# Will this change to a Trainium2 kernel pass its check?

The kernel runs 3 model parts in a row (glmedge, zamba, falcon3) on the 8 cores of one Trainium2 chip. It is written with Tile and Bass and kept as a source tree under src/, which a build step joins into one file. The check builds it, runs it in the instruction-level simulator with the race detector on, and compares the outputs with a reference. The source before the change passes.

## The change

~~~diff
--- a/src/glmedge/finish.py
+++ b/src/glmedge/finish.py
@@ -8,7 +8,7 @@
         g.all_x2 = k.arena.tile(X2, [P, TILES, OWN], BF16, "x2")
     x2 = g.x2[i] = g.all_x2[:, i, :]
     k.nc.vector.tensor_tensor(x2, total, g.x1[i][:], ALU.add)
-    yield (1500, 1500, 3500)[i]
+    yield (1500, 5000, 2500)[i]
     send_turned(k, i, x2, k.vectors.own("g_a_zamba"))
     if i == TILES - 1:
         yield k.exchange.left(("b", i)) + 3000
--- a/src/zamba/chain.py
+++ b/src/zamba/chain.py
@@ -1,13 +1,15 @@
 from src.zamba.conv import convolve_states, convolve_values
-from src.zamba.decay import fades, step_sizes
+from src.zamba.decay import begin_steps, fades, step_sizes
 from src.zamba.link import links
 from src.zamba.mix import mix, values_by_token
 from src.zamba.out import turn_gated
 def decays_and_links(k, z, i):
     while i and i - 1 not in z.gated:
         yield 300
+    begin_steps(k, z, i)
+    yield 2500
     steps = step_sizes(k, z, i)
-    yield 4500
+    yield 2500
     fades(k, z, i, steps)
     yield 1000
     convolve_states(k, z, i)
--- a/src/zamba/decay.py
+++ b/src/zamba/decay.py
@@ -1,20 +1,21 @@
 from src.common.types import ACT, ALU, BF16, F32, P
 from src.zamba.config import HEADS
 from src.zamba.plan import DECAYS, FADE, STEPS
-def step_sizes(k, z, i):
+def begin_steps(k, z, i):
     nc = k.nc
-    x, e, dt = z.small(0, "dt_x"), z.small(1, "dt_e"), z.small(2 + i % 2, "dt")
+    x, e = z.x[i], z.e[i] = z.small(0, "dt_x"), z.small(1, "dt_e")
     nc.vector.scalar_tensor_tensor(x[:], z.steps[i], z.factor[i][:], z.bias, ALU.mult, ALU.add)
     nc.scalar.activation(e[:], x[:], ACT.Abs)
     k.tables.exp(e[:], e[:], scale=-1.0)
     k.tables.log(e[:], e[:], bias=1.0)
-    nc.vector.scalar_tensor_tensor(dt[:], x[:], 0.0, e[:], ALU.max, ALU.add)
-    log = z.small(4, "log_decay", BF16)
+def step_sizes(k, z, i):
+    nc = k.nc
+    dt, log = z.dt[i], z.log[i] = z.small(2 + i % 2, "dt"), z.small(4, "log_decay", BF16)
+    nc.vector.scalar_tensor_tensor(dt[:], z.x[i][:], 0.0, z.e[i][:], ALU.max, ALU.add)
     nc.vector.tensor_tensor(log[:], dt[:], z.rate, ALU.mult)
     steps = k.arena.tile(STEPS, [P, HEADS, P], BF16, "steps", i)
     later = k.consts.upto[:].unsqueeze(1).to_broadcast([P, HEADS, P])
     nc.vector.tensor_tensor(steps[:], later, log[:].unsqueeze(2).to_broadcast([P, HEADS, P]), ALU.mult)
-    z.dt[i], z.log[i] = dt, log
     return steps
 def fades(k, z, i, steps):
     nc, c = k.nc, k.consts
--- a/src/zamba/finish.py
+++ b/src/zamba/finish.py
@@ -6,9 +6,10 @@
 def finish(k, z, i, x2):
     nc = k.nc
     yield k.exchange.left(("a", i)) + (0, 3000, 0)[i] + 1500
+    factor = z.end_factor(i)
+    rstd_of_parts(k, factor[:], sums(k.exchange.a[i][:]), ALL_CHANNELS, EPS)
+    yield 1500
     total = add_parts(k, k.exchange.a[i][:])
-    factor = z.stat(3)
-    rstd_of_parts(k, factor[:], sums(k.exchange.a[i][:]), ALL_CHANNELS, EPS)
     if i == 0:
         z.all_x3 = k.arena.tile(X3, [P, TILES, OWN], BF16, "x3")
     x3 = z.x3[i] = z.all_x3[:, i, :]
--- a/src/zamba/inproj.py
+++ b/src/zamba/inproj.py
@@ -7,6 +7,7 @@
     nc = k.nc
     factor = z.factor[i] = z.stat(i)
     rstd_of_parts(k, factor[:], sums(k.exchange.b[i][:]), WIDTH, EPS)
+    yield 2500
     diagonal = k.arena.tile(DIAGONAL, [P, 2, P], BF16, "diagonal", i)
     nc.vector.tensor_scalar_mul(diagonal[:, 0, :], k.consts.ident[:], factor[:])
     nc.vector.scalar_tensor_tensor(diagonal[:, 1, :], k.consts.ident[:], factor[:], diagonal[:, 0, :], ALU.mult, ALU.subtract)
--- a/src/zamba/plan.py
+++ b/src/zamba/plan.py
@@ -4,7 +4,7 @@
 from src.common.types import ALU, BF16, F32, KT, P, TILES, TOKENS, WIDTH
 from src.zamba.config import ALL_CHANNELS, CHANNELS, GROUPS, HEADS, NAME, STATE, TAPS
 WZ, WVAL, WBC, WDT, WO = Place("zin", 0), Place("zin", 16384), Place("zin", 32768), Place("zin", 36864), Place("qkv", 0)
-SKIP = Place("const", 3936)
+SKIP, FACTORS = Place("const", 3936), Place("const", 4064, 32, TILES)
 U, INTER, TAPS_D, SKIP_D = (Place("temp_b", at) for at in (0, 3872, 14592, 19712))
 VAL_T, GATED = Place("temp_b", 4896), Place("temp_b", 4896)
 PUT, GET = Place("temp_b", 5920, 256, TILES), Place("temp_b", 6688)
@@ -17,12 +17,14 @@
     def __init__(self, k):
         self.k, self.w = k, k.of(NAME)
         self.put, self.get, self.decayed, self.factor, self.silu_z, self.dt, self.log = {}, {}, {}, {}, {}, {}, {}
-        self.fade, self.decays, self.cross, self.row, self.steps, self.u_bank, self.val_t, self.gated, self.mix_t = {}, {}, {}, {}, {}, {}, {}, {}, {}
+        self.fade, self.decays, self.cross, self.row, self.x, self.e, self.steps, self.u_bank, self.val_t, self.gated, self.mix_t = ({} for _ in range(11))
         self.x3 = {}
     def small(self, n, name, dtype=F32):
         return self.k.arena.tile(SMALL, [P, HEADS], dtype, name, n)
     def stat(self, n):
         return self.k.arena.tile(STATS, [P, 1], F32, "zstat", n)
+    def end_factor(self, i):
+        return self.k.arena.tile(FACTORS, [P, 1], F32, "end_factor", i)
     def parts(self, rank):
         group = rank // 2 * STATE
         starts = (rank * CHANNELS, ALL_CHANNELS + group, ALL_CHANNELS + GROUPS * STATE + group)
~~~

## Review

The change adds a FACTORS place at const 4064 and splits step_sizes in two. Hazards named: FACTORS at const 4064 to 4160 over another tenant; dt_x and dt_e held across a yield; engine order. Which Places lie in const or temp_b?

~~~text
$ grep -rnE 'Place\("(const|temp_b)"|\("const"|"const"' src
src/common/arena.py:13:    "const": 4288,
src/common/consts.py:4:AT = {name: Place("const", 256 * i) for i, name in enumerate(("ident", "upto", "after", "ones", "hide"))}
src/common/consts.py:5:EPSILONS = Place("const", 256 * len(AT))
src/common/vectors.py:4:RAW, TURNED, ROW, SPREAD = Place("const", 1344), Place("const", 1600), Place("const", 1728), Place("const", 2304)
src/common/vectors.py:5:PAIRS_RAW, PAIRS = Place("const", 4160), Place("const", 4192)
src/zamba/plan.py:7:SKIP = Place("const", 3936)
src/zamba/plan.py:8:U, INTER, TAPS_D, SKIP_D = (Place("temp_b", at) for at in (0, 3872, 14592, 19712))
src/zamba/plan.py:9:VAL_T, GATED = Place("temp_b", 4896), Place("temp_b", 4896)
src/zamba/plan.py:10:PUT, GET = Place("temp_b", 5920, 256, TILES), Place("temp_b", 6688)
src/zamba/plan.py:11:VAL_DT, MIX_T, DECAYED = Place("temp_b", 6944), Place("temp_b", 6944), Place("temp_b", 7968, 1024, 2)
src/zamba/plan.py:12:STEPS, FADE, CROSS = Place("temp_b", 10016), Place("temp_b", 10016), Place("temp_b", 12064)
src/zamba/plan.py:13:FACTOR_ROW, DIAGONAL, DECAYS = Place("temp_b", 12832, 512, 2), Place("temp_b", 13856), Place("temp_b", 14368)
src/zamba/plan.py:14:SILU_Z, SMALL, STATS = Place("temp_b", 20736, 1024, 2), Place("temp_b", 22784, 32, 5), Place("temp_b", 14464, 32, 4)
src/glmedge/plan.py:9:COS, SIN, GAIN, GAIN_RAW = (Place("const", at) for at in (3456, 3648, 3840, 3904))
src/glmedge/plan.py:10:STATS, FACTORS = Place("temp_b", 14080, 32, 16), Place("const", 4064, 32, TILES)
src/glmedge/plan.py:11:QK, TURNED_QK, BY_COS, BY_SIN = (Place("temp_b", at) for at in (0, 1536, 2304, 3072))
src/glmedge/plan.py:12:V, K_T, Q_T = Place("temp_b", 3840, 256, TILES), Place("temp_b", 4608), Place("temp_b", 5376, 512, 2)
src/glmedge/plan.py:13:PROBS, PROBS_T, MIXED = Place("temp_b", 6400, 1536, 2), Place("temp_b", 9472, 1536, 2), Place("temp_b", 12544, 512, TILES)
src/falcon3/plan.py:7:SEL, SEL_X, BY_ROW = Place("const", 3968), Place("const", 4000), Place("const", 4224)
src/falcon3/plan.py:8:KEYS = Place("temp_b", 0, 2048, 4), Place("temp_a", 0, 2048, 4)
~~~

The Places show glmedge/plan.py line 10 also puts FACTORS at const 4064, 32 bytes by TILES, exactly the bytes of the new zamba FACTORS; falcon3 SEL_X starts at const 4000. Where are FACTORS and the factors used across src?

~~~text
$ grep -rnE 'FACTORS|SEL_X|\bSEL\b|factor|BY_ROW|\.stat\(|\.small\(' src
src/schedule.py:46:    first, second = Side(mlp.factor(k, g, 0)), Side(mlp.factor(k, g, 1))
src/schedule.py:60:            loom.until(lambda: i + 1 in g.factor_m, *sides)
src/schedule.py:75:            factor = Side(mlp.factor(k, g, 2))
src/schedule.py:76:            sides.append(factor)
src/schedule.py:86:    yield from inproj.factors(k, z, i)
src/zamba/mix.py:5:def scaled(k, out, values, factors, on=None):
src/zamba/mix.py:7:    (on or k.nc.vector).tensor_tensor(by_head(out), by_head(values), factors.unsqueeze(2).to_broadcast([P, HEADS, HEAD]), ALU.mult)
src/zamba/inproj.py:6:def factors(k, z, i):
src/zamba/inproj.py:8:    factor = z.factor[i] = z.stat(i)
src/zamba/inproj.py:9:    rstd_of_parts(k, factor[:], sums(k.exchange.b[i][:]), WIDTH, EPS)
src/zamba/inproj.py:11:    nc.vector.tensor_scalar_mul(diagonal[:, 0, :], k.consts.ident[:], factor[:])
src/zamba/inproj.py:12:    nc.vector.scalar_tensor_tensor(diagonal[:, 1, :], k.consts.ident[:], factor[:], diagonal[:, 0, :], ALU.mult, ALU.subtract)
src/zamba/inproj.py:14:    bank = k.arena.single("factor_row")
src/zamba/inproj.py:17:    z.row[i] = k.arena.tile(FACTOR_ROW, [P, P], F32, "factor_row", i)
src/zamba/inproj.py:53:    k.tables.silu(z.silu_z[i][:], bank[:, :CHANNELS], scale=z.factor[i][:])
src/zamba/decay.py:6:    x, e, dt = z.small(0, "dt_x"), z.small(1, "dt_e"), z.small(2 + i % 2, "dt")
src/zamba/decay.py:7:    nc.vector.scalar_tensor_tensor(x[:], z.steps[i], z.factor[i][:], z.bias, ALU.mult, ALU.add)
src/zamba/decay.py:12:    log = z.small(4, "log_decay", BF16)
src/zamba/plan.py:19:        self.put, self.get, self.decayed, self.factor, self.silu_z, self.dt, self.log = {}, {}, {}, {}, {}, {}, {}
src/zamba/finish.py:10:    factor = z.stat(3)
src/zamba/finish.py:11:    rstd_of_parts(k, factor[:], sums(k.exchange.a[i][:]), ALL_CHANNELS, EPS)
src/zamba/finish.py:15:    nc.vector.scalar_tensor_tensor(x3, total, factor[:], x2, ALU.mult, ALU.add)
src/zamba/out.py:9:    gated, square = z.gated[i], z.stat(3)
src/glmedge/prologue.py:8:        factor(k, g, i)
src/glmedge/prologue.py:24:        factor(k, g, i)
src/glmedge/prologue.py:25:def factor(k, g, i):
src/glmedge/prologue.py:26:    total = g.factor[i] = g.stat(i)
src/glmedge/mlp.py:8:from src.glmedge.plan import FACTORS, HID, HID_T, SILU
src/glmedge/mlp.py:11:def factor(k, g, i):
src/glmedge/mlp.py:13:    g.factor_m[i] = g.stat(i, place=FACTORS)
src/glmedge/mlp.py:14:    rstd_of_parts(k, g.factor_m[i][:], sums(k.exchange.b[i][:]), WIDTH, EPS)
src/glmedge/mlp.py:16:    nc, pipe, factor = k.nc, k.pipe, g.factor_m[i]
src/glmedge/mlp.py:24:            pipe.act(lambda: nc.scalar.activation(silu[half][:], gate[:, :HALF], ACT.Silu, scale=factor[:]))
src/glmedge/mlp.py:26:            pipe.dve(lambda: nc.vector.scalar_tensor_tensor(out, up[:, :HALF], factor[:], silu[half][:], ALU.mult, ALU.mult), after_act=count)
src/glmedge/mlp.py:27:        finished = [factor, *(t for half in halves for t in (*banks[half], silu[half], g.hid[i, half]))]
src/glmedge/plan.py:10:STATS, FACTORS = Place("temp_b", 14080, 32, 16), Place("const", 4064, 32, TILES)
src/glmedge/plan.py:28:        self.v, self.x1, self.factor, self.factor_m, self.qk, self.hid, self.hid_t = {}, {}, {}, {}, {}, {}, {}
src/glmedge/attention.py:15:    softmax(k, probs[:, :, :seen], scores[:, :, :seen], g.stat(4 + i, 4), SCALE)
src/glmedge/qkv.py:13:    nc.scalar.activation(g.qk[i][:], bank[:, :384], ACT.Copy, scale=g.factor[i][:])
src/glmedge/qkv.py:15:    nc.vector.tensor_scalar_mul(g.v[i][:], bank[:, 384:512], g.factor[i][:])
(47 lines in all)
~~~

The grep shows glmedge/mlp.py line 13 allocates FACTORS for each tile. What do finished and the zamba part after line 80 of src/schedule.py run, and in which order?

~~~text
$ cat -n src/schedule.py | sed -n '80,130p'
80	def finished(k, g, z, i):
81	    end = glmedge_finish.finish(k, g, i)
82	    while i not in g.x2:
83	        yield next(end)
84	    after = next(end, 0)
85	    yield k.exchange.left(("b", i)) + (4000, 9000, 5000)[i]
86	    yield from inproj.factors(k, z, i)
87	    if after:
88	        yield 1000
89	        yield from end
90	def zamba_part(k, g, z, f, sides):
91	    loom = k.loom
92	    turned = Side(keys.turn_keys(k, f, 1))
93	    ends, before = [turned], None
94	    def first_output():
95	        yield from zamba_finish.finish(k, z, 0, g.x2[0])
96	        yield 3000
97	        while not turned.done:
98	            yield 500
99	        falcon3_rope.spread_zero(k, f)
100	        yield from falcon3_chain.decode(k, f, z.x3[0])
101	    for i in range(3):
102	        rest = sides + ends
103	        if i:
104	            loom.until(lambda: i in z.row, *rest)
105	            loom.weave(inproj.project_steps_and_states(k, z, i), before, *rest)
106	        first = Side(chain.decays_and_links(k, z, i))
107	        if i:
108	            loom.weave(inproj.project_values(k, z, i, (0, 1)), before, first, *rest)
109	            loom.until(lambda: before.done, before, first, *rest)
110	            k.stream.need("out")
111	            loom.weave(out.project_out(k, z, i - 1), first, *rest)
112	            ends.append(Side(first_output() if i == 1 else zamba_finish.finish(k, z, i - 1, g.x2[i - 1])))
113	            rest = sides + ends
114	        loom.weave(inproj.project_values(k, z, i, (2, 3)), first, *rest)
115	        before = Side(chain.values_and_mix(k, z, i))
116	        k.stream.need("gate")
117	        loom.weave(inproj.project_gate(k, z, i), first, before, *rest)
118	        loom.until(lambda: first.done, first, before, *rest)
119	    loom.until(lambda: before.done, before, *ends)
120	    loom.weave(out.project_out(k, z, 2), *ends)
121	    k.root.store()
122	    ends.append(Side(zamba_finish.finish(k, z, 2, g.x2[2])))
123	    loom.until(lambda: all(side.done for side in sides + ends), *sides, *ends)
124	def run(k):
125	    g, z, f = Glmedge(k), Zamba(k), Falcon3(k)
126	    with k.tc.manual_schedule(engines=ENGINES):
127	        loads(k, g, z, f)
128	        sides = mlp_part(k, g, z, f, attention_part(k, g))
129	        f.load_weights()
130	        zamba_part(k, g, z, f, sides)
~~~

Lines 80 to 130 show first_output starts zamba finish 0 at i equal to 1, after mlp_part. How does Side, weave and until in src/common/weave.py step the generators, so that the new yields can change instruction order?

~~~text
$ cat -n src/common/weave.py | sed -n '1,33p'
1	COLUMNS_PER_NS = 1.5
2	class Side:
3	    def __init__(self, steps, wait=0):
4	        self.steps, self.wait, self.done = steps, wait, False
5	    def pass_time(self, ns):
6	        self.wait -= ns
7	        while not self.done and self.wait <= 0:
8	            wait = next(self.steps, None)
9	            self.done, self.wait = wait is None, wait or 0
10	    def drain(self):
11	        for _ in self.steps:
12	            pass
13	        self.done = True
14	def drain(*sides):
15	    for side in sides:
16	        side.drain()
17	class Loom:
18	    def __init__(self):
19	        self.clock, self.stream = 0, None
20	    def _pass_time(self, ns, sides):
21	        self.clock += ns
22	        for side in sides:
23	            side.pass_time(ns)
24	    def weave(self, main, *sides):
25	        for columns in main:
26	            ns = columns / COLUMNS_PER_NS
27	            self._pass_time(ns, sides)
28	            self.stream.pass_time(ns)
29	    def until(self, ready, *sides):
30	        while not ready():
31	            self._pass_time(250, sides)
32	    def reach(self, time, *sides):
33	        self.until(lambda: self.clock >= time, *sides)
~~~

weave.py lines 5 to 15 show a Side steps whenever its wait expires, so a yield lets other Sides issue in between. What does src/zamba/chain.py run before and after step_sizes, so that the life of dt_x and dt_e across the new yield can be followed?

~~~text
$ cat -n src/zamba/chain.py | sed -n '1,26p'
1	from src.zamba.conv import convolve_states, convolve_values
2	from src.zamba.decay import fades, step_sizes
3	from src.zamba.link import links
4	from src.zamba.mix import mix, values_by_token
5	from src.zamba.out import turn_gated
6	def decays_and_links(k, z, i):
7	    while i and i - 1 not in z.gated:
8	        yield 300
9	    steps = step_sizes(k, z, i)
10	    yield 4500
11	    fades(k, z, i, steps)
12	    yield 1000
13	    convolve_states(k, z, i)
14	    yield 2500
15	    links(k, z, i)
16	def values_and_mix(k, z, i):
17	    yield 1200
18	    convolve_values(k, z, i)
19	    yield 1500
20	    with_dt = values_by_token(k, z, i)
21	    yield 1200
22	    while i not in z.silu_z:
23	        yield 300
24	    mix(k, z, i, with_dt)
25	    yield 2000
26	    turn_gated(k, z, i)
~~~

dt_x and dt_e now span a 2500 yield. The SEL_X tile starts at const 4000. How large does falcon3/plan.py make SEL_X?

~~~text
$ cat -n src/falcon3/plan.py | sed -n '1,59p'
1	from src.common.arena import Place
2	from src.common.stream import Weight
3	from src.common.types import ALU, BF16, P, WIDTH
4	from src.falcon3.config import BATCH, FIRST, HEAD, HEADS, NAME, STEP
5	WQ, WK, WV, WO = Place("gate_up", 0), Place("gate_up", 16384), Place("gate_up", 24576), Place("gate_up", 32768)
6	VALUES, KEYS_T = Place("down", 0), (Place("wo", 0), Place("down", 16384))
7	SEL, SEL_X, BY_ROW = Place("const", 3968), Place("const", 4000), Place("const", 4224)
8	KEYS = Place("temp_b", 0, 2048, 4), Place("temp_a", 0, 2048, 4)
9	BY_COS, BY_SIN, TURNED, V_NEW, PART = (Place("temp_a", at) for at in (0, 1024, 2048, 2560, 0))
10	Q_SPREAD, SCORES, PROBS = Place("temp_a", 4096), Place("temp_a", 4096), Place("temp_a", 5152)
11	X_T, OUT = Place("temp_a", 6144), Place("temp_a", 6144)
12	Q_T, K_NEW, DIAGONAL, P_NEW, MIX_T, FACTOR, STATS, SQUARES, PROBS_T = (
13	    Place("temp_a", at) for at in (7168, 7296, 7360, 7424, 7488, 7616, 7680, 7712, 5696)
14	)
15	ROWS_T, SENT = Place("temp_a", 7840), Place("temp_a", 3072)
16	class Falcon3:
17	    def __init__(self, k):
18	        self.k, self.w, self.keys = k, k.of(NAME), {}
19	    def tile(self, place, shape, dtype, name):
20	        return self.k.arena.tile(place, shape, dtype, name)
21	    def load_vectors(self):
22	        w, v = self.w, self.k.vectors
23	        v.pair("g_a_falcon", w["g_a"])
24	        for name in ("cos", "sin"):
25	            v.spread(name, w[name][0, :])
26	    def make_constants(self):
27	        nc = self.k.nc
28	        self.cos, self.sin = self.k.vectors.on_all("cos"), self.k.vectors.on_all("sin")
29	        nc.vector.memset(self.cos[96:, :], 1.0)
30	        nc.vector.memset(self.sin[96:, :], 0.0)
31	        self.by_row = self.tile(BY_ROW, [P, HEADS, 4, 4], BF16, "by_row")
32	        self.sel, self.sel_x = self.tile(SEL, [P, 4, 4], BF16, "sel"), self.tile(SEL_X, [P, 2, BATCH], BF16, "sel_x")
33	        self._ones(self.by_row, [[-16, HEADS], [-36, 4], [-1, 4]], 0)
34	        self._ones(self.sel, [[-36, 4], [-1, 4]], 0)
35	        self._ones(self.sel, [[-36, 4], [-1, 4]], -16, clear=False)
36	        self._ones(self.sel_x, [[-STEP * BATCH, 2], [-STEP, BATCH]], -FIRST)
37	    def _ones(self, tile, pattern, base, clear=True):
38	        if clear:
39	            self.k.nc.vector.memset(tile[:], 0.0)
40	        self.k.nc.gpsimd.affine_select(
41	            out=tile[:], in_=tile[:], compare_op=ALU.not_equal, fill=1.0, base=base, pattern=pattern, channel_multiplier=1
42	        )
43	    def load_weights(self):
44	        k, w = self.k, self.w
45	        self.wq, self.wk, self.wv = (
46	            Weight(k, at, f"f{name}", WIDTH, n, 2, "pair") for at, name, n in ((WQ, "wq", HEADS * HEAD), (WK, "wk", HEAD), (WV, "wv", HEAD))
47	        )
48	        for weight, name in ((self.wq, "w_q"), (self.wk, "w_k"), (self.wv, "w_v")):
49	            weight.add("falcon3 qkv", w[name])
50	        self.values = []
51	        for first in range(0, BATCH, 4):
52	            tile = self.tile(Place(VALUES.region, VALUES.offset + first * 1024), [P, 4, 2 * HEAD], BF16, f"values{first}")
53	            source = self.cached("v_past", slice(first, first + 4))
54	            k.stream.add("falcon3 values", tile, *((tile[:, b, :], source[:, b, :]) for b in range(4)))
55	            self.values.append(tile)
56	        self.wo = Weight(k, WO, "fwo", HEADS * HEAD, WIDTH, 1)
57	        self.wo.add("falcon3 out", w["w_o"])
58	    def cached(self, name, batches):
59	        return self.w[name][batches].rearrange("b o (p n) e -> p b (o n e)", p=P)
~~~

falcon3/plan.py line 32 sizes SEL_X as 2 by BATCH in bf16 from const 4000, so its end against 4064 depends on BATCH. What are BATCH, CHANNELS, HEADS, HEAD and TILES in the config and type files?

~~~text
$ grep -rnE '^[A-Z_, ]+ = .*[0-9]|_spread\b|def spread' src
src/common/arena.py:19:BANK = 2048
src/common/arena.py:36:    MAIN, SIDE, SINGLE = (0, 2), (4,), (6, 7)
src/common/stream.py:5:DEPTH, RUN = 16, 512
src/common/stream.py:6:RATE = 300.0
src/common/weave.py:1:COLUMNS_PER_NS = 1.5
src/common/root.py:6:NODE = 128
src/common/consts.py:3:NEVER = -1.0e30
src/common/consts.py:4:AT = {name: Place("const", 256 * i) for i, name in enumerate(("ident", "upto", "after", "ones", "hide"))}
src/common/consts.py:5:EPSILONS = Place("const", 256 * len(AT))
src/common/vectors.py:4:RAW, TURNED, ROW, SPREAD = Place("const", 1344), Place("const", 1600), Place("const", 1728), Place("const", 2304)
src/common/vectors.py:5:PAIRS_RAW, PAIRS = Place("const", 4160), Place("const", 4192)
src/common/vectors.py:6:MOST, WIDEST, OWNERS = 32, 288, 4
src/common/vectors.py:27:    def spread(self, name, source):
src/common/exchange.py:3:ROW = OWN + 2
src/common/exchange.py:4:RING_A, RING_B = Place("ring_a", 0, 4128, 3), Place("ring_b", 0, 4128, 3)
src/common/exchange.py:5:SMALL = Place("small_x", 0)
src/common/exchange.py:7:LANES = 24
src/common/exchange.py:8:LATENCY = 7000
src/common/types.py:6:P = 128
src/common/types.py:7:TOKENS = 384
src/common/types.py:8:TILES = 3
src/common/types.py:9:WIDTH = 2048
src/common/types.py:10:CORES = 8
src/common/residual.py:7:SENT, JUNK = Place("resid", 4608, 544, TILES), Place("resid", 6240)
src/common/residual.py:8:PARTIAL, TOTAL = Place("partial", 0, 4128, 2), Place("temp_a", 8192)
src/zamba/config.py:3:HEADS, HEAD, STATE = 8, 64, 64
src/zamba/config.py:5:ALL_CHANNELS, GROUPS = 4096, 4
src/zamba/config.py:6:TAPS = 4
src/zamba/config.py:7:EPS = 1e-05
src/zamba/plan.py:6:WZ, WVAL, WBC, WDT, WO = Place("zin", 0), Place("zin", 16384), Place("zin", 32768), Place("zin", 36864), Place("qkv", 0)
src/zamba/plan.py:7:SKIP = Place("const", 3936)
src/zamba/plan.py:8:U, INTER, TAPS_D, SKIP_D = (Place("temp_b", at) for at in (0, 3872, 14592, 19712))
src/zamba/plan.py:9:VAL_T, GATED = Place("temp_b", 4896), Place("temp_b", 4896)
src/zamba/plan.py:10:PUT, GET = Place("temp_b", 5920, 256, TILES), Place("temp_b", 6688)
src/zamba/plan.py:11:VAL_DT, MIX_T, DECAYED = Place("temp_b", 6944), Place("temp_b", 6944), Place("temp_b", 7968, 1024, 2)
src/zamba/plan.py:12:STEPS, FADE, CROSS = Place("temp_b", 10016), Place("temp_b", 10016), Place("temp_b", 12064)
src/zamba/plan.py:13:FACTOR_ROW, DIAGONAL, DECAYS = Place("temp_b", 12832, 512, 2), Place("temp_b", 13856), Place("temp_b", 14368)
src/zamba/plan.py:14:SILU_Z, SMALL, STATS = Place("temp_b", 20736, 1024, 2), Place("temp_b", 22784, 32, 5), Place("temp_b", 14464, 32, 4)
src/zamba/plan.py:15:TILES_U = CHANNELS // P + 1
src/glmedge/config.py:3:HEADS, HEAD = 2, 128
(80 lines in all)
~~~

In which banks does src/zamba/inproj.py keep z.steps and u_bank?

~~~text
$ cat -n src/zamba/inproj.py | sed -n '1,53p'
1	from src.common.exchange import sums
2	from src.common.norms import rstd_of_parts
3	from src.common.types import ALU, BF16, F32, KT, P, WIDTH
4	from src.zamba.config import CHANNELS, EPS, HEADS, TAPS
5	from src.zamba.plan import DIAGONAL, FACTOR_ROW, SILU_Z, TILES_U
6	def factors(k, z, i):
7	    nc = k.nc
8	    factor = z.factor[i] = z.stat(i)
9	    rstd_of_parts(k, factor[:], sums(k.exchange.b[i][:]), WIDTH, EPS)
10	    diagonal = k.arena.tile(DIAGONAL, [P, 2, P], BF16, "diagonal", i)
11	    nc.vector.tensor_scalar_mul(diagonal[:, 0, :], k.consts.ident[:], factor[:])
12	    nc.vector.scalar_tensor_tensor(diagonal[:, 1, :], k.consts.ident[:], factor[:], diagonal[:, 0, :], ALU.mult, ALU.subtract)
13	    yield 1500
14	    bank = k.arena.single("factor_row")
15	    for part in range(2):
16	        nc.tensor.matmul(bank[:, :P], k.consts.ones[:], diagonal[:, part, :], start=part == 0, stop=part == 1)
17	    z.row[i] = k.arena.tile(FACTOR_ROW, [P, P], F32, "factor_row", i)
18	    nc.scalar.copy(z.row[i][:], bank[:, :P])
19	def to_tokens(k, z, i, row, tiles):
20	    count = tiles.stop - tiles.start
21	    raw = z.u_bank[i][tiles.start // (TILES_U - 1)][:, : count * P].rearrange("p (m f) -> p m f", m=count)
22	    out = z.u[:, tiles, TAPS - 1 + i * P : TAPS - 1 + i * P + P]
23	    k.nc.vector.tensor_tensor(out, raw, row[:].unsqueeze(1).to_broadcast([P, count, P]), ALU.mult)
24	def project_steps_and_states(k, z, i):
25	    nc = k.nc
26	    z.u_bank[i] = [k.arena.main(n, f"u{n}") for n in range(2)]
27	    bank = z.u_bank[i][1]
28	    z.steps[i] = bank[:, P : P + HEADS]
29	    for n in range(KT):
30	        k.stream.mark = nc.tensor.matmul(z.steps[i], k.exchange.operand(i, n), z.wdt[:, n, :], start=n == 0, stop=n == KT - 1).ins.name
31	        yield 50
32	    for n in range(KT):
33	        k.stream.mark = nc.tensor.matmul(bank[:, :P], z.wbc[:, n, :], k.exchange.operand(i, n), start=n == 0, stop=n == KT - 1).ins.name
34	        yield P
35	    to_tokens(k, z, i, z.row[i], slice(TILES_U - 1, TILES_U))
36	def project_values(k, z, i, tiles):
37	    bank = z.u_bank[i][0]
38	    for m in tiles:
39	        for n in range(KT):
40	            w = z.wval[n, m * P : m * P + P]
41	            to = bank[:, m * P : m * P + P]
42	            k.stream.mark = k.nc.tensor.matmul(to, w, k.exchange.operand(i, n), start=n == 0, stop=n == KT - 1).ins.name
43	            yield P
44	    if m == TILES_U - 2:
45	        to_tokens(k, z, i, z.row[i], slice(0, TILES_U - 1))
46	def project_gate(k, z, i):
47	    bank = k.arena.main(2, "z")
48	    for n in range(KT):
49	        to = bank[:, :CHANNELS]
50	        k.stream.mark = k.nc.tensor.matmul(to, k.exchange.operand(i, n), z.wz[n], start=n == 0, stop=n == KT - 1).ins.name
51	        yield CHANNELS
52	    z.silu_z[i] = k.arena.tile(SILU_Z, [P, CHANNELS], BF16, "silu_z", i)
53	    k.tables.silu(z.silu_z[i][:], bank[:, :CHANNELS], scale=z.factor[i][:])
~~~

inproj.py line 47 to 53 sets silu_z at the end of project_gate, and steps live in a main bank; the end of SEL_X is still open as BATCH was cut off. The new chain adds 500 to the time of links, so what does src/zamba/mix.py read from fade, decays, cross and dt?

~~~text
$ cat -n src/zamba/mix.py | sed -n '1,37p'
1	from src.common.transposes import turn
2	from src.common.types import ALU, BF16, P, TILES
3	from src.zamba.config import CHANNELS, HEAD, HEADS
4	from src.zamba.plan import DECAYED, GATED, INTER, TILES_U, VAL_DT
5	def scaled(k, out, values, factors, on=None):
6	    by_head = lambda v: v.rearrange("p (h e) -> p h e", h=HEADS)
7	    (on or k.nc.vector).tensor_tensor(by_head(out), by_head(values), factors.unsqueeze(2).to_broadcast([P, HEADS, HEAD]), ALU.mult)
8	def values_by_token(k, z, i):
9	    bank = k.arena.single("val", BF16)
10	    turn(k.nc, k.consts, bank[:].rearrange("p (n f) -> p n f", n=8), [z.val_t[i][:, m, :] for m in range(TILES_U - 1)])
11	    with_dt = k.arena.tile(VAL_DT, [P, CHANNELS], BF16, "val_dt", i)
12	    scaled(k, with_dt[:], bank[:, :CHANNELS], z.dt[i][:])
13	    return with_dt
14	def mix(k, z, i, with_dt):
15	    nc = k.nc
16	    both = k.arena.wide("mix")
17	    own, before = both[:, :CHANNELS], both[:, 512:]
18	    for m in range(TILES_U - 1):
19	        nc.tensor.matmul(own[:, m * P : m * P + P], z.val_t[i][:, m, :], z.skip_d[:, m, :], start=m == 0, stop=False, skip_group_check=True)
20	    for h in range(HEADS):
21	        at = slice(h * HEAD, h * HEAD + HEAD)
22	        nc.tensor.matmul(own[:, at], z.fade[i][:, h, :], with_dt[:, at], start=False, stop=h == HEADS - 1, skip_group_check=True)
23	    gated = z.gated[i] = k.arena.tile(GATED, [P, CHANNELS], BF16, "gated", i)
24	    if i:
25	        for j in range(i):
26	            nc.tensor.matmul(before, z.cross[i][:, j, :], z.decayed[j][:], start=j == 0, stop=j == i - 1)
27	        inter = k.arena.tile(INTER, [P, CHANNELS], BF16, "inter", i)
28	        scaled(k, inter[:], before, z.decays[i][:, 1, :])
29	        nc.vector.tensor_tensor(inter[:], own, inter[:], ALU.add)
30	        nc.vector.tensor_tensor(gated[:], inter[:], z.silu_z[i][:], ALU.mult)
31	    else:
32	        nc.vector.tensor_tensor(gated[:], own, z.silu_z[i][:], ALU.mult)
33	    if i < TILES - 1:
34	        for j in range(i):
35	            scaled(k, z.decayed[j][:], z.decayed[j][:], z.decays[i][:, 2, :], on=nc.gpsimd)
36	        z.decayed[i] = k.arena.tile(DECAYED, [P, CHANNELS], BF16, "decayed", i)
37	        scaled(k, z.decayed[i][:], with_dt[:], z.decays[i][:, 0, :], on=nc.gpsimd)
~~~

The order of links before mix is a hazard, since both run as Sides with fixed yields. What does link.py hold, and which dictionaries does it set?

~~~text
$ grep -rnE . src/zamba/link.py
1:from src.common.types import ALU, BF16, P
2:from src.zamba.config import HEADS
3:from src.zamba.plan import CROSS
4:def links(k, z, i):
5:    nc = k.nc
6:    bank = k.arena.single("cross")[:].rearrange("p (j f) -> p j f", j=4)
7:    for j in range(i + 1):
8:        nc.tensor.matmul(bank[:, j, :], z.put[j][:], z.get[i][:], start=True, stop=True)
9:    cross = z.cross[i] = k.arena.tile(CROSS, [P, 3, P], BF16, "cross", i)
10:    nc.vector.tensor_tensor(cross[:, i, :], bank[:, i, :], k.consts.upto[:], ALU.mult)
11:    if i:
12:        nc.vector.tensor_copy(cross[:, :i, :], bank[:, :i, :])
13:    nc.vector.tensor_tensor(z.fade[i][:], z.fade[i][:], cross[:, i, :].unsqueeze(1).to_broadcast([P, HEADS, P]), ALU.mult)
~~~

SEL_X ends at const 4064 exactly only if BATCH is 16. What values do BATCH, STEP and FIRST have in src/falcon3/config.py, whose lines the earlier grep cut off?

~~~text
$ grep -rnE . src/falcon3/config.py
1:from src.common.spec import EIGHT, FOUR, HALF, cols, rows
2:NAME = "falcon3"
3:BATCH, HEADS, HEAD, CACHE = 16, 2, 256, 256
4:FIRST, STEP = 1, 2
5:EPS = 1e-06
6:SCALE = 0.0625
7:SPEC = {
8:    "w_q": cols(FOUR), "w_k": cols(FOUR), "w_v": cols(FOUR), "w_o": rows(FOUR), "g_a": (EIGHT,),
9:    "k_past": (HALF, FOUR, None, None), "v_past": (HALF, FOUR, None, None),
10:}
~~~

BATCH is 16, so SEL_X ends at 4000 + 2*16*2 = 4064, clear of FACTORS. link.py line 13 multiplies z.fade by cross and mix.py line 22 reads z.fade, with no test between them. The order of emission for tile 0 is the weightiest hazard. The step counts for tile 0 depend on CHANNELS, KT and on stream.need leaving the Sides alone. How are CHANNELS and KT defined, and where are need and pass_time found?

~~~text
$ grep -rnE 'CHANNELS = |CHANNELS,|KT = |def need|pass_time|def release|def _issue|\.drain\(' src
src/common/stream.py:31:    def release(self, count):
src/common/stream.py:34:    def need(self, label):
src/common/weave.py:5:    def pass_time(self, ns):
src/common/weave.py:16:        side.drain()
src/common/weave.py:20:    def _pass_time(self, ns, sides):
src/common/weave.py:23:            side.pass_time(ns)
src/common/weave.py:27:            self._pass_time(ns, sides)
src/common/weave.py:28:            self.stream.pass_time(ns)
src/common/weave.py:31:            self._pass_time(250, sides)
src/common/types.py:12:KT = WIDTH // P
src/build.py:175:    def needs(a, b, seen):  # whether loading a needs b loaded first
src/zamba/mix.py:3:from src.zamba.config import CHANNELS, HEAD, HEADS
src/zamba/config.py:4:CHANNELS = HEADS * HEAD
src/zamba/config.py:5:ALL_CHANNELS, GROUPS = 4096, 4
src/zamba/inproj.py:4:from src.zamba.config import CHANNELS, EPS, HEADS, TAPS
src/zamba/plan.py:5:from src.zamba.config import ALL_CHANNELS, CHANNELS, GROUPS, HEADS, NAME, STATE, TAPS
src/zamba/plan.py:28:        starts = (rank * CHANNELS, ALL_CHANNELS + group, ALL_CHANNELS + GROUPS * STATE + group)
src/zamba/plan.py:29:        return [bass.ds(start, width) for start, width in zip(starts, (CHANNELS, STATE, STATE))]
src/zamba/plan.py:65:        self.wz, self.wval = (Weight(k, at, name, WIDTH, CHANNELS, 2, "pair") for at, name in ((WZ, "wz"), (WVAL, "wval")))
src/zamba/plan.py:77:        self.wo = Weight(k, WO, "zwo", CHANNELS, WIDTH, 1)
src/zamba/finish.py:5:from src.zamba.config import ALL_CHANNELS, EPS
src/zamba/finish.py:11:    rstd_of_parts(k, factor[:], sums(k.exchange.a[i][:]), ALL_CHANNELS, EPS)
~~~

The step counts for tile 0 put mix ahead of links, and mix has no test for links. Does the check on the changed kernel report wrong outputs, or another failure?

## Verdict

1. The change moves delays, holds dt_x and dt_e across 2500, puts zamba's end factor at const 4064 and moves links from 8000 to 8500 of yields (4500+1000+2500; 2500+2500+1000+2500).
2. Memory: SEL_X ends at 4000+2*16*2=4064; PAIRS_RAW starts at 4160=4064+3*32. glmedge's FACTORS are read in mlp.py, emitted before zamba_part. dt_x and dt_e are taken again after first.done (schedule.py 118).
3. Order for tile 0: nothing makes mix wait for links; mix reads z.fade at mix.py line 22, while link.py line 13 multiplies it by cross. Timing alone ordered them.
4. Old: step_sizes at value step 1; 31 steps of 85.33 leave 1854.67; fades at gate step 6, convolve_states at 9; seven steps of 341.33 leave 110.67; links at 250 pass 1. That ends first and with it the loop of schedule.py line 118; mix comes later, in the weave of line 105 for tile 1.
5. New: begin_steps at value step 1, step_sizes at 31, fades at gate step 8, convolve_states at 11; five steps leave 793.33, so links at pass 4. values_and_mix: gate steps 1, 5, 10, 14, polls at 15 and 16, leaving 300, so mix at pass 2.
6. mix 0 therefore reads fade before cross is applied: finite, unmasked weights. A race is not likely. Outputs are wrong.

Forecast: wrong values.

## The check

~~~text
tile_stack_glmedge_zamba_falcon3.py: 48 modules, 1567 lines
Relative error of output 0 in the simulator: 4.297e-03
Relative error of output 1 in the simulator: 2.605e-01
Relative error of output 2 in the simulator: 4.733e-01
E   AssertionError: relative error 2.604934e-01 > 2e-2 in output 1
E   assert 0.260493364586436 < 0.02
1 failed
~~~

## Finding the cause

The check answered with wrong outputs: output 0 is within tolerance, outputs 1 and 2 are off by 2.605e-01 and 4.733e-01, which fits mix of tile 0 ahead of links. Does a test for z.cross in the poll of values_and_mix bring the outputs back within 2e-2?

The check names relative error 2.604934e-01 in output 1, with output 0, the glmedge result, correct. In zamba/chain.py the added begin_steps and its yields of 2500 and 2500 replace one of 4500, so links(0) is emitted at pass 4 of the loom.until on first.done (schedule.py line 118). values_and_mix polls only z.silu_z, set at the end of project_gate, and emits mix(0) at pass 2. mix.py line 22 then multiplies by z.fade[0] before link.py line 13 has multiplied that tile by cross, so tile 0 gets unmasked decay weights without the state products. Before the change links(0) came at pass 1, ahead of mix, by its delays alone. links sets z.cross[i] in the same step as the multiplication.

~~~diff
--- a/src/zamba/chain.py
+++ b/src/zamba/chain.py
@@ -21,7 +21,7 @@
     yield 1500
     with_dt = values_by_token(k, z, i)
     yield 1200
-    while i not in z.silu_z:
+    while i not in z.silu_z or i not in z.cross:
         yield 300
     mix(k, z, i, with_dt)
     yield 2000
~~~

The kernel likely builds and passes: links(0) is emitted at pass 4, first in the order of Sides, and mix(0) follows in the same pass. Outputs 1 and 2 likely fall to errors well below 2e-2, and output 0 likely stays at 4.297e-03.

~~~text
tile_stack_glmedge_zamba_falcon3.py: 48 modules, 1567 lines
Relative error of output 0 in the simulator: 4.297e-03
Relative error of output 1 in the simulator: 6.472e-03
Relative error of output 2 in the simulator: 7.220e-03
1 passed
~~~

## Why

In src/zamba/chain.py the change replaced one delay of 4500 by two of 2500. By the step counts, links of tile 0 then came two passes after mix, whose poll tested z.silu_z alone. So mix.py line 22 read z.fade[0] before link.py line 13 multiplied it by cross. The changed kernel failed with errors of 2.605e-01 in output 1 and 4.733e-01 in output 2. With z.cross added to that poll and the rest of the change kept, the errors were 6.472e-03 and 7.220e-03, and the check passed. The runs print no emission order, so the pass numbers rest on the count.

In these versions the check passed where links of tile 0 preceded mix, by delays alone before the change and by the z.cross test afterwards, and failed where the count put mix first.

Read before the verdict: src/schedule.py:80-130, src/common/weave.py:1-33, src/zamba/chain.py:1-26, src/falcon3/plan.py:1-59, src/zamba/inproj.py:1-53, src/zamba/mix.py:1-37.
